# Will this change to a Trainium2 kernel pass its check?

The kernel runs 3 model parts in a row (beit, dsv2, gptneo) on the 8 cores of one Trainium2 chip. It is written with Tile and Bass and kept as a source tree under src/, which a build step joins into one file. The check builds it, runs it in the instruction-level simulator with the race detector on, and compares the outputs with a reference. The source before the change passes.

## The change

~~~diff
--- a/src/beit/finish.py
+++ b/src/beit/finish.py
@@ -15,5 +15,5 @@
     sb, (group, own) = env.sb, place(t)
     every = sb["dsv2.hT"][:, :, :, own] if group == 0 else sb["beit.y0_all"][:]
     to = env.outs[0][t * 128 : (t + 1) * 128, :]
-    return output.rows(env, every, sb[f"beit.y_flat{t % 2}"], sb[f"beit.y_rows{t % 2}"], to)
+    return output.rows(env, every, sb[f"beit.y_flat{t}"], sb[f"beit.y_rows{t}"], to)
 
--- a/src/beit/plan.py
+++ b/src/beit/plan.py
@@ -29,12 +29,12 @@
     Buf("beit.w_down", (MT, D), BF, "start", "dsv2.hand"),
     *(Buf(f"beit.part{t}", (D,), BF, "beit.ffn", "dsv2.hand") for t in range(TT)),
     *(Buf(f"beit.yT{g}", (KT, (b - a) * SHARE), BF, "beit.ffn", "dsv2.experts") for g, (a, b) in enumerate(GROUPS)),
-    *(Buf(f"beit.y_flat{i}", (KT, 128), BF, "dsv2.experts", "neo.cache") for i in range(2)),
-    *(Buf(f"beit.y_rows{i}", (D,), BF, "dsv2.experts", "neo.cache") for i in range(2)),
+    *(Buf(f"beit.y_flat{t}", (KT, 128), BF, "dsv2.attention", "dsv2.norm") for t in range(TT)),
+    *(Buf(f"beit.y_rows{t}", (D,), BF, "dsv2.attention", "dsv2.norm") for t in range(TT)),
     Buf("beit.mix_all", (TT, 128), BF, "beit.qkv", "dsv2.hand"),
     *(Buf(f"beit.h2T_all{t}", (8, KT, SHARE), BF, "beit.qkv", "dsv2.hand") for t in range(TT)),
     Buf("beit.parts", (TT, D), BF, "beit.qkv", "dsv2.hand"),
-    Buf("beit.y0_all", (8, KT, SHARE), BF, "dsv2.attention", "dsv2.experts"),
+    Buf("beit.y0_all", (8, KT, SHARE), BF, "dsv2.attention", "dsv2.norm"),
 ]
 LANDING_LATE = ("beit.y0_all",)
 LANDING = ("beit.mix_all", *(f"beit.h2T_all{t}" for t in range(TT)), "beit.parts")
--- a/src/common/output.py
+++ b/src/common/output.py
@@ -7,10 +7,12 @@
     nc.vector.tensor_copy(order[:, :, :half], every[:, :, :half])
     nc.scalar.copy(order[:, :, half:], every[:, :, half:])
     yield
-    for j in range(0, blocks, 8):
+    yield from turned(env, lambda j: flat[:, j, :], out, to)
+def turned(env, columns, out, to):
+    for j in range(0, out.shape[1] // 128, 8):
         ps = env.ps.take(TURN, (8, 128), BF)
         for i in range(8):
-            nc.tensor.transpose(ps[:, i, :], flat[:, j + i, :], env.k["eye"])
+            env.nc.tensor.transpose(ps[:, i, :], columns(j + i), env.k["eye"])
         env.evac.copy(out[:, j * 128 : (j + 8) * 128], ps[:].rearrange("p j f -> p (j f)"))
         yield
     env.store(to, out[:])
--- a/src/dsv2/finish.py
+++ b/src/dsv2/finish.py
@@ -4,11 +4,13 @@
 def run(env, a):
     nc, sb, y = env.nc, env.sb, env.sb[f"dsv2.yT{a}"]
     ps = reduce.columns(env, sb["dsv2.parts"][:, a], KT)
-    nc.vector.tensor_tensor(y[:], ps[:], sb["dsv2.x2T"][:, a], ALU.add)
-    env.ex.gather(sb[f"dsv2.y_all{a}"][:], y[:], "R p j t -> S p R j t")
+    nc.vector.tensor_tensor(y[:].rearrange("p t j -> p j t"), ps[:], sb["dsv2.x2T"][:, a], ALU.add)
+    env.ex.gather(everyone(env, a), y[:], "R p t j -> S p R t j")
     yield
+def everyone(env, a):
+    return env.sb[f"dsv2.h2T_all{a}"][:].rearrange("p r j t -> p r (j t)").rearrange("p r (t j) -> p r t j", j=KT)
 def rows(env, a):
-    sb = env.sb
     to = env.outs[1][a * 128 : (a + 1) * 128, :]
-    return output.rows(env, sb[f"dsv2.y_all{a}"][:], sb[f"dsv2.y_flat{a}"], sb[f"dsv2.y_rows{a % 2}"], to)
+    tokens = everyone(env, a).rearrange("p r t j -> p (r t) j")
+    return output.turned(env, lambda j: tokens[:, :, j], env.sb[f"dsv2.y_rows{a % 2}"], to)
 
--- a/src/dsv2/plan.py
+++ b/src/dsv2/plan.py
@@ -40,17 +40,15 @@
     *(Buf(f"dsv2.{n}{i}", (128,), BF, "dsv2.experts", "neo.attention") for n in ("silu", "lifted") for i in range(3)),
     *(Buf(f"dsv2.hid{a}", (MT, 128), BF, "dsv2.experts", "neo.last" if a == 1 else LAST[a]) for a in range(TT)),
     Buf("dsv2.w_down", (MT, D), BF, "dsv2.experts", "neo.attention"),
-    *(Buf(f"dsv2.yT{a}", (KT, SHARE), BF, "dsv2.experts", "end") for a in range(TT)),
-    *(Buf(f"dsv2.y_flat{a}", (KT, 128), BF, "neo.last", "end") for a in range(TT)),
+    *(Buf(f"dsv2.yT{a}", (SHARE, KT), BF, "dsv2.experts", "end") for a in range(TT)),
     *(Buf(f"dsv2.y_rows{i}", (D,), BF, "neo.last", "end") for i in range(2)),
-    Buf("dsv2.hT", (8, KH, OWN), BF, "beit.qkv", "dsv2.experts"),
+    Buf("dsv2.hT", (8, KH, OWN), BF, "beit.qkv", "dsv2.norm"),
     Buf("dsv2.latT", (8, BLOCKS, OWN), BF, "beit.qkv", "dsv2.attention"),
-    *(Buf(f"dsv2.y_all{a}", (8, KT, SHARE), BF, "dsv2.attention", "end") for a in range(TT)),
     Buf("dsv2.parts", (TT, D), BF, "dsv2.attention", "end"),
-    *(Buf(f"dsv2.h2T_all{a}", (8, KT, SHARE), BF, "dsv2.attention", LAST[a]) for a in range(TT)),
+    *(Buf(f"dsv2.h2T_all{a}", (8, KT, SHARE), BF, "dsv2.attention", "end") for a in range(TT)),
 ]
 HANDED = ("dsv2.hT", "dsv2.latT")
-LANDING = ("dsv2.parts", *(f"dsv2.y_all{a}" for a in range(TT)), *(f"dsv2.h2T_all{a}" for a in range(TT)))
+LANDING = ("dsv2.parts", *(f"dsv2.h2T_all{a}" for a in range(TT)))
 def loads(env):
     ins = env.ins
     whole = lambda tile: tile[:]
--- a/src/gptneo/norm.py
+++ b/src/gptneo/norm.py
@@ -1,7 +1,8 @@
 from src.common import norms
+from src.dsv2.finish import everyone
 from src.gptneo.config import B, EPS
 def rows_before(env):
-    return env.sb["dsv2.y_all2"][:, 7]
+    return everyone(env, 2)[:, 7].rearrange("p t j -> p j t")
 def run(env):
     env.vec.turn("neo")
     x = rows_before(env)
--- a/src/gptneo/plan.py
+++ b/src/gptneo/plan.py
@@ -7,9 +7,9 @@
     *vectors.bufs("neo", VECTORS, "neo.attention", "dsv2.attention"),
     Buf("neo.k_past", (B, HEADS, DH), BF, "dsv2.experts", "neo.attention"),
     Buf("neo.kT", (HEADS, B, PAST), BF, "neo.attention", "neo.attention"),
-    *(Buf(f"neo.w_{n}", (KT, HEADS * DH), BF, "neo.cache", "neo.attention") for n in "qkv"),
-    Buf("neo.v_past", (B, HEADS, DH), BF, "neo.last", "neo.attention"),
-    Buf("neo.w_o", (HEADS, D), BF, "neo.cache", "neo.attention"),
+    *(Buf(f"neo.w_{n}", (KT, HEADS * DH), BF, "dsv2.experts", "neo.attention") for n in "qkv"),
+    Buf("neo.v_past", (B, HEADS, DH), BF, "dsv2.experts", "neo.attention"),
+    Buf("neo.w_o", (HEADS, D), BF, "dsv2.experts", "neo.attention"),
     Buf("neo.b_o", (QUARTER,), BF, "dsv2.attention", "end"),
     Buf("neo.hT", (KT, B), BF, "neo.cache", "neo.attention"),
     Buf("neo.q", (PAIRS,), BF, "neo.attention", "neo.attention"),
@@ -34,9 +34,9 @@
     cache = lambda ap: ap.rearrange("b h r e -> r b h e")
     out = [load._replace(at="w4") for load in vectors.loads("neo", VECTORS, ins)]
     out += [Load("neo.k_past", whole, cache(ins["gptneo_k_past"][:, :, :, :]), at="w5")]
-    out += [Load(f"neo.w_{n}", whole, blocks(ins[f"gptneo_w_{n}"][:, :])) for n in "qkv"]
-    out.append(Load("neo.v_past", whole, cache(ins["gptneo_v_past"][:, :, :, :])))
-    out.append(Load("neo.w_o", whole, blocks(ins["gptneo_w_o"][:, :])))
+    out += [Load(f"neo.w_{n}", whole, blocks(ins[f"gptneo_w_{n}"][:, :]), at="w5") for n in "qkv"]
+    out.append(Load("neo.v_past", whole, cache(ins["gptneo_v_past"][:, :, :, :]), at="w5"))
+    out.append(Load("neo.w_o", whole, blocks(ins["gptneo_w_o"][:, :]), at="w5"))
     for c in range(4):
         quarter = ins["gptneo_b_o"][c * QUARTER : (c + 1) * QUARTER]
         out.append(Load("neo.b_o", lambda tile, c=c: tile[32 * c : 32 * c + B], quarter.partition_broadcast(B), at="w4"))
--- a/src/schedule.py
+++ b/src/schedule.py
@@ -70,63 +70,70 @@
     env.phase("dsv2.attention")
     landing = [env.sb[n] for n in (*beit_plan.LANDING_LATE, *dsv2_plan.LANDING, *neo_plan.LANDING)]
     with env.ex.open("dsv2", landing, 14):
-        norms_left = second_attention(env)
-        last_attention(env, *experts(env, norms_left))
+        last_attention(env, experts(env, second_attention(env)))
 def second_attention(env):
     stages = (dsv2_query.run, dsv2_lift.run, dsv2_attention.run, dsv2_project.run, dsv2_project.norm)
     Q, L, A, P, N = ([stage(env, a) for a in range(3)] for stage in stages)
+    first = [beit_finish.rows(env, t) for t in range(4)]
+    beit_finish.send_first(env)
+    steps(*first[1:])
     steps(*Q)
     steps(L[0], Q[0], A[0])
     env.stream.issue("w4", env.marks["dsv2.lift"])
-    steps(L[1], A[0], L[2], A[0], Q[2], P[0], A[2], Q[1], A[2], A[1], A[2])
+    steps(L[1], A[0], L[2], A[0], Q[2], P[0], A[2], Q[1], first[1], A[2], A[1], first[2], A[2])
     env.phase("dsv2.norm")
-    steps(N[0], A[1], N[0])
+    steps(first[0], N[0], A[1], N[0])
     env.tc.no_sync_barrier()
-    steps(P[2], A[1], P[1])
+    steps(P[2], first[3], A[1], first[0], P[1])
+    run_all(*first)
     return N
 def experts(env, N):
     stages = (dsv2_experts.up, dsv2_experts.down, dsv2_finish.run)
     U, D, F = ((lambda a, *columns, stage=stage: stage(env, a, *columns)) for stage in stages)
+    barrier = env.tc.no_sync_barrier
     env.phase("dsv2.experts")
     run_all(U(0, range(0, 2)))
     steps(N[2])
-    env.tc.no_sync_barrier()
+    barrier()
     run_all(U(0, range(2, 4)), N[2])
-    env.tc.no_sync_barrier()
+    barrier()
     env.stream.issue("w5", env.marks["dsv2.norm.last"])
-    run_all(U(0, range(4, 7)), N[1])
-    beit_finish.send_first(env)
-    first = [beit_finish.rows(env, t) for t in range(4)]
-    steps(first[1], first[2])
-    run_all(U(2), D(0))
+    run_all(U(0, range(4, 6)))
+    steps(N[1])
+    barrier()
+    run_all(U(0, range(6, 7)), N[1])
+    barrier()
+    run_all(U(2), D(2))
+    dsv2_experts.send(env, 2)
+    run_all(D(0))
     dsv2_experts.send(env, 0)
-    steps(first[1], first[2])
-    steps(first[1], first[2], first[3], first[0])
-    run_all(D(2))
-    dsv2_experts.send(env, 2)
-    run_all(first[3], first[0])
-    env.phase("neo.cache", env.marks["dsv2_up2"])
+    barrier()
+    env.phase("neo.cache")
+    run_all(F(2))
+    barrier()
+    run_all(U(1, range(0, 4)))
+    barrier()
+    norm = neo_norm.run(env)
     run_all(F(0))
-    env.tc.no_sync_barrier()
-    run_all(U(1), F(2))
-    norms.load_tables(env, env.marks["dsv2_up1"])
+    steps(norm, norm)
+    barrier()
+    run_all(U(1, range(4, 7)))
+    barrier()
+    norms.load_tables(env, env.marks["dsv2_up1.last"])
     env.phase("neo.last")
-    second = [dsv2_finish.rows(env, a) for a in range(3)]
-    steps(second[0])
-    run_all(D(1))
+    run_all(norm, D(1))
     dsv2_experts.send(env, 1)
-    return second, F(1)
-def last_attention(env, second, finish):
+    return F(1)
+def last_attention(env, finish):
+    rows = [dsv2_finish.rows(env, a) for a in range(3)]
     env.phase("neo.attention")
-    run_all(second[0])
-    weave(neo_norm.run(env), neo_cache.run(env))
+    run_all(neo_cache.run(env), neo_qkv.run(env))
     attention = neo_attention.run(env)
-    run_all(neo_qkv.run(env))
     steps(attention, attention)
     run_all(finish, attention, neo_project.run(env), neo_finish.base(env))
-    run_all(second[2])
+    run_all(rows[2], rows[0])
     env.tc.no_sync_barrier()
-    run_all(second[1], neo_finish.run(env))
+    run_all(rows[1], neo_finish.run(env))
 def run(env):
     with env.tc.manual_schedule(engines={ENG.PE, ENG.Pool}):
         first_half(env)
~~~

## Review

The change moves finish rows, gptneo weights and gathers among phases and reuses dsv2.h2T_all as a landing tile. How does src/schedule.py open the second half before the change?

~~~text
$ cat -n src/schedule.py | sed -n '1,80p'
1	from src.beit import attention as beit_attention
2	from src.beit import ffn as beit_ffn
3	from src.beit import finish as beit_finish
4	from src.beit import norm as beit_norm
5	from src.beit import plan as beit_plan
6	from src.beit import project as beit_project
7	from src.beit import qkv as beit_qkv
8	from src.beit.config import ORDER
9	from src.common import norms, warm
10	from src.common.order import pipeline, steps, weave
11	from src.common.order import run as run_all
12	from src.common.types import ENG
13	from src.dsv2 import attention as dsv2_attention
14	from src.dsv2 import experts as dsv2_experts
15	from src.dsv2 import finish as dsv2_finish
16	from src.dsv2 import fold as dsv2_fold
17	from src.dsv2 import hand as dsv2_hand
18	from src.dsv2 import lift as dsv2_lift
19	from src.dsv2 import plan as dsv2_plan
20	from src.dsv2 import project as dsv2_project
21	from src.dsv2 import query as dsv2_query
22	from src.gptneo import attention as neo_attention
23	from src.gptneo import cache as neo_cache
24	from src.gptneo import finish as neo_finish
25	from src.gptneo import norm as neo_norm
26	from src.gptneo import plan as neo_plan
27	from src.gptneo import project as neo_project
28	from src.gptneo import qkv as neo_qkv
29	PHASES = [
30	    "start", "beit.qkv", "beit.attention", "beit.ffn", "dsv2.hand", "dsv2.attention", "dsv2.norm",
31	    "dsv2.experts", "neo.cache", "neo.last", "neo.attention", "end",
32	]
33	def first_half(env):
34	    env.phase("start")
35	    norms.load_tables(env)
36	    warm.spin(env, 34)
37	    env.stream.issue("s1")
38	    env.load_own([*beit_plan.own_loads(env), *dsv2_plan.own_loads(env)])
39	    env.stream.issue("s2")
40	    env.stream.issue("small")
41	    env.phase("beit.qkv")
42	    with env.ex.open("beit", [env.sb[n] for n in (*beit_plan.LANDING, *dsv2_plan.HANDED)], 14):
43	        weave(beit_norm.run(env), beit_qkv.run(env))
44	        env.phase("beit.attention")
45	        env.stream.issue("s3")
46	        attention = [beit_attention.run(env, t) for t in ORDER]
47	        next(attention[0])
48	        beit_qkv.values(env)
49	        pipeline(attention)
50	        beit_norm.own(env)
51	        beit_project.fold_bias(env)
52	        warm.spin(env, 6)
53	        run_all(beit_project.run(env, 0), beit_project.run(env, 1))
54	        env.tc.no_sync_barrier()
55	        env.phase("beit.ffn")
56	        env.vec.turn("dsv2")
57	        dsv2_fold.tables(env)
58	        dsv2_fold.run(env)
59	        U = lambda t: beit_ffn.run(env, t)
60	        F = lambda t: beit_finish.run(env, t)
61	        warm.spin(env, 4)
62	        pipeline([U(1), U(2), U(3)])
63	        env.stream.issue("w2", env.marks["beit.up1"])
64	        env.phase("dsv2.hand")
65	        weave(F(1), U(0))
66	        norms.load_tables(env, env.marks["beit.up0.last"])
67	        run_all(F(2), F(3), dsv2_hand.run(env), F(0))
68	        warm.spin(env, 8)
69	def second_half(env):
70	    env.phase("dsv2.attention")
71	    landing = [env.sb[n] for n in (*beit_plan.LANDING_LATE, *dsv2_plan.LANDING, *neo_plan.LANDING)]
72	    with env.ex.open("dsv2", landing, 14):
73	        norms_left = second_attention(env)
74	        last_attention(env, *experts(env, norms_left))
75	def second_attention(env):
76	    stages = (dsv2_query.run, dsv2_lift.run, dsv2_attention.run, dsv2_project.run, dsv2_project.norm)
77	    Q, L, A, P, N = ([stage(env, a) for a in range(3)] for stage in stages)
78	    steps(*Q)
79	    steps(L[0], Q[0], A[0])
80	    env.stream.issue("w4", env.marks["dsv2.lift"])
~~~

The second half opens one exchange named dsv2 over its landing tiles with count 14, and issues stream w4 after mark dsv2.lift. Which files does src hold?

~~~text
$ wc -l src/*
    1 src/NAME
   27 src/beit/attention.py
   25 src/beit/config.py
   25 src/beit/ffn.py
   18 src/beit/finish.py
   25 src/beit/norm.py
   56 src/beit/plan.py
   41 src/beit/project.py
   24 src/beit/qkv.py
  206 src/build.py
   56 src/common/arena.py
   15 src/common/banks.py
   42 src/common/consts.py
   20 src/common/env.py
   17 src/common/evac.py
   25 src/common/exchange.py
    4 src/common/matmul.py
   60 src/common/norms.py
   27 src/common/order.py
   16 src/common/output.py
   62 src/common/pipes.py
    7 src/common/reduce.py
   17 src/common/softmax.py
   64 src/common/stream.py
    6 src/common/turn.py
   12 src/common/types.py
   37 src/common/vectors.py
    6 src/common/warm.py
   24 src/dsv2/attention.py
   16 src/dsv2/config.py
   28 src/dsv2/experts.py
   13 src/dsv2/finish.py
   30 src/dsv2/fold.py
   48 src/dsv2/hand.py
   20 src/dsv2/lift.py
   80 src/dsv2/plan.py
   22 src/dsv2/project.py
   23 src/dsv2/query.py
   31 src/gptneo/attention.py
   12 src/gptneo/cache.py
   10 src/gptneo/config.py
   27 src/gptneo/finish.py
    9 src/gptneo/norm.py
   43 src/gptneo/plan.py
    8 src/gptneo/project.py
   13 src/gptneo/qkv.py
   32 src/main.py
  133 src/schedule.py
 1563 total
~~~

The list names src/common/exchange.py. How does src/dsv2/experts.py name sections, send its products and treat the new column ranges?

~~~text
$ cat -n src/dsv2/experts.py | sed -n '1,28p'
1	from src.common import pipes
2	from src.common.banks import HIGH
3	from src.common.types import ACT
4	from src.dsv2.config import EXPERT, HID, KT, MT
5	SIZES = [min(128, HID - m * 128) for m in range(MT)]
6	def up(env, a, columns=range(MT)):
7	    sb, here, acts = env.sb, slice(a * 128, (a + 1) * 128), env.sb[f"dsv2.h2T_all{a}"]
8	    block = lambda w: lambda m: [(w[:, j, m * 128 : m * 128 + SIZES[m]], acts[:, :, j, :]) for j in range(KT)]
9	    def factors(m):
10	        if m * 128 >= EXPERT:
11	            return None
12	        return sb["dsv2.gate" if m * 128 + SIZES[m] <= EXPERT else "dsv2.gate_mixed"]
13	    weight = lambda m: factors(m) and factors(m)[:, here]
14	    scratch = [(sb[f"dsv2.silu{i}"], sb[f"dsv2.lifted{i}"]) for i in range(3)]
15	    weigh = {f.tensor.name: f for f in map(factors, columns) if f}.values()
16	    hid, gate, lift = sb[f"dsv2.hid{a}"], sb["dsv2.w_gate"], sb["dsv2.w_up"]
17	    sizes = {m: SIZES[m] for m in columns}
18	    pipes.gated(
19	        env, f"dsv2_up{a}", hid, sizes, block(gate), block(lift), ACT.Silu, weight, scratch, (acts, gate, lift), weigh
20	    )
21	    yield
22	def down(env, a):
23	    sb, part, hid, w = env.sb, env.sb[f"dsv2.part{a}"], env.sb[f"dsv2.hid{a}"], env.sb["dsv2.w_down"]
24	    pipes.rows(env, f"dsv2_down{a}", part, lambda cols: [(hid[:n, m, :], w[:n, m, cols]) for m, n in enumerate(SIZES)], (hid, w), ring=HIGH)
25	    yield
26	def send(env, a):
27	    sb, part = env.sb, env.sb[f"dsv2.part{a}"]
28	    env.ex.swap(sb["dsv2.parts"][:, a], part[:], "R (S t) n -> S (R t) n")
~~~

How does the exchange set targets and semaphores for gathers and landings?

~~~text
$ cat -n src/common/exchange.py | sed -n '1,25p'
1	from src.common.types import ALL
2	class Exchange:
3	    def __init__(self, tc):
4	        self.tc, self.handle, self.next = tc, None, 0
5	    def open(self, name, landing, count):
6	        return Opened(self, name, [t[:] for t in landing], count)
7	    def _send(self, dst, src, hold=False, **pattern):
8	        sem = self.handle.sems[self.next]
9	        self.next += 1
10	        with self.tc.high_priority():
11	            inc = self.handle.remote_dma_broadcast_einops(dst, src, remote_sem=sem, **pattern)
12	        return self.handle.wait_inc(sem, inc, acquire=[dst], block_collective=hold)
13	    def gather(self, dst, src, pattern, hold=False):
14	        return self._send(dst, src, hold, repeat=pattern)
15	    def swap(self, dst, src, pattern):
16	        return self._send(dst, src, rearrange=pattern)
17	class Opened:
18	    def __init__(self, exchange, name, landing, count):
19	        self.exchange = exchange
20	        self.context = exchange.tc.collective(replica_groups=ALL, shared_outs=landing, sems=count, stream=name)
21	    def __enter__(self):
22	        self.exchange.handle, self.exchange.next = self.context.__enter__(), 0
23	    def __exit__(self, *error):
24	        self.exchange.handle = None
25	        return self.context.__exit__(*error)
~~~

experts.py reads dsv2.h2T_all in up, and exchange.py takes one of the opened semaphores per send and acquires the destination. Hazards named: arena bytes shared by retimed tiles, remote writes of y onto dsv2.h2T_all under readers, the 14 send order, mark and phase waits, PSUM rings. How does arena.py place and order tiles?

~~~text
$ cat -n src/common/arena.py | sed -n '1,56p'
1	from random import Random
2	from typing import NamedTuple
3	from src.common.types import F32, P
4	ALIGN = 64
5	class Buf(NamedTuple):
6	    name: str
7	    shape: tuple
8	    dtype: object
9	    first: str
10	    last: str
11	    rows: int = P
12	    @property
13	    def bytes(self):
14	        n = 4 if self.dtype == F32 else 2
15	        for s in self.shape:
16	            n *= s
17	        return -(-n // ALIGN) * ALIGN
18	def fit(order, spans):
19	    offsets, done = {}, []
20	    for b in order:
21	        lo, hi = spans[b.name]
22	        taken = sorted((offsets[o.name], offsets[o.name] + o.bytes) for o in done if spans[o.name][0] <= hi and lo <= spans[o.name][1])
23	        spot = 0
24	        for start, end in taken:
25	            if spot + b.bytes <= start:
26	                break
27	            spot = max(spot, end)
28	        offsets[b.name] = spot
29	        done.append(b)
30	    return offsets, max(offsets[b.name] + b.bytes for b in order)
31	def place(bufs, stages, tries=60):
32	    at = {name: i for i, name in enumerate(stages)}
33	    spans = {b.name: (at[b.first], at[b.last]) for b in bufs}
34	    assert len(spans) == len(bufs), "two buffers of one name"
35	    assert all(lo <= hi for lo, hi in spans.values()), "a span that ends before it begins"
36	    life = {b.name: spans[b.name][1] - spans[b.name][0] + 1 for b in bufs}
37	    draw, best = Random(1), None
38	    for n in range(tries):
39	        blur = 0 if n < 2 else 1.5
40	        weight = {b.name: b.bytes * (life[b.name] if n else 1) * 2 ** draw.uniform(-blur, blur) for b in bufs}
41	        found = fit(sorted(bufs, key=lambda b: (-weight[b.name], b.name)), spans)
42	        if best is None or found[1] < best[1]:
43	            best = found
44	    return best
45	class Arena:
46	    def __init__(self, pool, bufs, stages):
47	        self.pool, self.bufs, self.made = pool, {b.name: b for b in bufs}, {}
48	        self.offsets, self.used = place(bufs, stages)
49	        self.at, self.now = {name: i for i, name in enumerate(stages)}, 0
50	    def __getitem__(self, name):
51	        b = self.bufs[name]
52	        assert self.at[b.first] <= self.now <= self.at[b.last], f"{name} used outside {b.first}..{b.last}"
53	        if name not in self.made:
54	            label = name.replace(".", "_")
55	            self.made[name] = self.pool.tile([b.rows, *b.shape], b.dtype, name=label, tag=label, offset=self.offsets[name])
56	        return self.made[name]
~~~

How do phases, marks and streams in stream.py gate loads of w5?

~~~text
$ cat -n src/common/stream.py | sed -n '1,64p'
1	from typing import NamedTuple
2	from src.common.order import after
3	RING = 70
4	PIECE = 1024
5	BYTES, LIMIT, SMALL = 1 << 19, 3 << 19, 1 << 16
6	class Load(NamedTuple):
7	    buf: str
8	    dst: object
9	    src: object
10	    queue: str = "sync"
11	    at: str = ""
12	class Piece(NamedTuple):
13	    buf: str
14	    dst: object
15	    src: object
16	    queue: str
17	    bytes: int
18	def cut(load, tile):
19	    dst, n = load.dst(tile), load.src.shape[-1]
20	    k = next(k for k in range(min(n, PIECE), 0, -1) if n % k == 0)
21	    out = []
22	    for c in range(0, n, k):
23	        to, of = dst[..., c : c + k], load.src[..., c : c + k]
24	        rows = max(1, BYTES // (256 * k)) if len(to.shape) == 3 else 1
25	        for j in range(0, to.shape[1], rows) if len(to.shape) == 3 else (None,):
26	            part = slice(j, min(j + rows, to.shape[1])) if j is not None else None
27	            cut_to, cut_of = (to, of) if part is None else (to[:, part], of[:, part])
28	            size = 2
29	            for s in cut_to.shape:
30	                size *= s
31	            out.append(Piece(load.buf, cut_to, cut_of, load.queue, size))
32	    return out
33	class Stream:
34	    def __init__(self, env, loads):
35	        self.env, self.waiting, self.turn = env, {}, 0
36	        self.sems = [env.tc.alloc_semaphore(f"stream{i}") for i in range(RING)]
37	        for load in loads:
38	            self.waiting.setdefault(load.at or env.sb.bufs[load.buf].first, []).append(load)
39	    def issue(self, stage, gate=None):
40	        loads = self.waiting.pop(stage, ())
41	        if not loads:
42	            return
43	        groups = {}
44	        for i, p in enumerate(p for load in loads for p in cut(load, self.env.sb[load.buf])):
45	            groups.setdefault((p.buf, i if p.bytes > SMALL else None), []).append(p)
46	        assert len(groups) <= RING, f"{stage}: {len(groups)} groups"
47	        sems = {key: self.sems[(self.turn + i) % RING] for i, key in enumerate(groups)}
48	        self.turn += len(groups)
49	        done = {(sems[key], 16 * len(pieces)): [self.env.sb[key[0]][:]] for key, pieces in groups.items()}
50	        with self.env.tc.tile_critical(name=f"stream_{stage.replace('.', '_')}", done=done) as section:
51	            self._start(groups, sems, stage.startswith("w"))
52	        if gate is not None:
53	            after(self.env.tc, section, gate)
54	    def _start(self, groups, sems, limit):
55	        nc, flying = self.env.nc, []
56	        for key, pieces in groups.items():
57	            size = sum(p.bytes for p in pieces)
58	            while flying and limit and sum(s for s, _, _ in flying) + size > LIMIT:
59	                _, sem, value = flying.pop(0)
60	                nc.sync.wait_ge(sem, value)
61	            for p in pieces:
62	                getattr(nc, p.queue).dma_start(p.dst, p.src).then_inc(sems[key], 16)
63	            if pieces[0].queue == "sync":
64	                flying.append((size, sems[key], 16 * len(pieces)))
~~~

Which tiles does src/dsv2/plan.py hold, and until which phases?

~~~text
$ cat -n src/dsv2/plan.py | sed -n '1,80p'
1	from src.common import vectors
2	from src.common.arena import Buf
3	from src.common.stream import Load
4	from src.common.types import BF, F32, SHARE
5	from src.dsv2.hand import BLOCKS
6	from src.dsv2.config import D, EXPERT, HEADS, HID, KH, KL, KT, KVW, LIFTW, MT, OWN, QW, SHARED, T, TT, VECTORS
7	LAST = ("dsv2.experts", "neo.cache", "dsv2.experts")
8	BUFS = [
9	    *vectors.bufs("dsv2", VECTORS, "dsv2.experts"),
10	    Buf("dsv2.w_q", (2, KH, QW), BF, "start", "beit.ffn"),
11	    Buf("dsv2.w_kv", (2, KH, KVW), BF, "start", "dsv2.hand"),
12	    Buf("dsv2.wf_q", (KH, QW), BF, "beit.ffn", "dsv2.attention"),
13	    *(Buf(f"dsv2.{n}", (TT, 32), BF, "start", "beit.ffn") for n in ("cos", "sin")),
14	    *(Buf(f"dsv2.{n}_own", (32,), BF, "start", "beit.ffn", OWN) for n in ("cos", "sin")),
15	    Buf("dsv2.wide", (TT, 128), BF, "beit.ffn", "beit.ffn"),
16	    *(Buf(f"dsv2.{n}T", (T,), BF, "beit.ffn", "dsv2.attention") for n in ("cos", "sin")),
17	    *(Buf(f"dsv2.{n}_ownT", (OWN,), BF, "beit.ffn", "dsv2.hand") for n in ("cos", "sin")),
18	    Buf("dsv2.latT_own", (BLOCKS, OWN), BF, "dsv2.hand", "dsv2.attention"),
19	    Buf("dsv2.qT", (HEADS, T), BF, "dsv2.attention", "dsv2.norm"),
20	    Buf("dsv2.q_raw", (T,), BF, "dsv2.attention", "dsv2.norm"),
21	    Buf("dsv2.q_norm", (T,), F32, "dsv2.attention", "dsv2.norm"),
22	    Buf("dsv2.q_sin", (T,), F32, "dsv2.attention", "dsv2.norm"),
23	    Buf("dsv2.q_rotT", (T,), BF, "dsv2.attention", "dsv2.norm"),
24	    Buf("dsv2.w_lift", (KL, LIFTW), BF, "start", "dsv2.attention"),
25	    Buf("dsv2.lat_flat", (KL, T), BF, "dsv2.attention", "dsv2.norm"),
26	    Buf("dsv2.kT", (HEADS, T), BF, "dsv2.attention", "dsv2.norm"),
27	    Buf("dsv2.k_rotT", (T,), BF, "dsv2.attention", "dsv2.norm"),
28	    Buf("dsv2.v", (TT, 256), BF, "dsv2.attention", "dsv2.norm"),
29	    *(Buf(f"dsv2.p{i}", (T,), BF, "dsv2.attention", "dsv2.norm") for i in range(4)),
30	    *(Buf(f"dsv2.pT{i}", (HEADS, TT, 128), BF, "dsv2.attention", "dsv2.norm") for i in range(2)),
31	    Buf("dsv2.mixT", (TT, HEADS, 128), BF, "dsv2.attention", "dsv2.norm"),
32	    Buf("dsv2.w_o", (2, D), BF, "start", "dsv2.norm"),
33	    *(Buf(f"dsv2.part{a}", (D,), BF, "dsv2.attention", "neo.attention") for a in range(TT)),
34	    Buf("dsv2.x2T", (TT, KT, SHARE), F32, "dsv2.norm", "end"),
35	    Buf("dsv2.h2T", (TT, KT, SHARE), BF, "dsv2.norm", "dsv2.experts"),
36	    Buf("dsv2.gate", (T,), BF, "start", "neo.cache"),
37	    Buf("dsv2.gate_mixed", (T,), BF, "start", "neo.cache"),
38	    Buf("dsv2.w_gate", (KT, HID), BF, "start", "neo.cache"),
39	    Buf("dsv2.w_up", (KT, HID), BF, "beit.ffn", "neo.cache"),
40	    *(Buf(f"dsv2.{n}{i}", (128,), BF, "dsv2.experts", "neo.attention") for n in ("silu", "lifted") for i in range(3)),
41	    *(Buf(f"dsv2.hid{a}", (MT, 128), BF, "dsv2.experts", "neo.last" if a == 1 else LAST[a]) for a in range(TT)),
42	    Buf("dsv2.w_down", (MT, D), BF, "dsv2.experts", "neo.attention"),
43	    *(Buf(f"dsv2.yT{a}", (KT, SHARE), BF, "dsv2.experts", "end") for a in range(TT)),
44	    *(Buf(f"dsv2.y_flat{a}", (KT, 128), BF, "neo.last", "end") for a in range(TT)),
45	    *(Buf(f"dsv2.y_rows{i}", (D,), BF, "neo.last", "end") for i in range(2)),
46	    Buf("dsv2.hT", (8, KH, OWN), BF, "beit.qkv", "dsv2.experts"),
47	    Buf("dsv2.latT", (8, BLOCKS, OWN), BF, "beit.qkv", "dsv2.attention"),
48	    *(Buf(f"dsv2.y_all{a}", (8, KT, SHARE), BF, "dsv2.attention", "end") for a in range(TT)),
49	    Buf("dsv2.parts", (TT, D), BF, "dsv2.attention", "end"),
50	    *(Buf(f"dsv2.h2T_all{a}", (8, KT, SHARE), BF, "dsv2.attention", LAST[a]) for a in range(TT)),
51	]
52	HANDED = ("dsv2.hT", "dsv2.latT")
53	LANDING = ("dsv2.parts", *(f"dsv2.y_all{a}" for a in range(TT)), *(f"dsv2.h2T_all{a}" for a in range(TT)))
54	def loads(env):
55	    ins = env.ins
56	    whole = lambda tile: tile[:]
57	    blocks = lambda ap: ap.rearrange("(j p) n -> p j n", p=128)
58	    halves = lambda ap: ap.rearrange("(h j p) n -> p h j n", h=2, p=128)
59	    out = vectors.loads("dsv2", VECTORS, ins)
60	    out += [Load(f"dsv2.{n}", whole, ins[f"dsv2_{n}"][:, :].rearrange("(a p) c -> p a c", p=128)) for n in ("cos", "sin")]
61	    out += [Load(f"dsv2.w_{n}", lambda tile, h=h: tile[:, h], halves(ins[f"dsv2_w_{n}"][:, :])[:, h], at=at) for n, at in (("kv", "s1"), ("q", "s2")) for h in (0, 1)]
62	    out.append(Load("dsv2.w_lift", whole, blocks(ins["dsv2_w_lift"][:, :]), at="w2"))
63	    out.append(Load("dsv2.w_o", whole, blocks(ins["dsv2_w_o"][:, :]), at="w2"))
64	    gates = ins["dsv2_gates"][:, :].rearrange("t x -> (t x)")
65	    out.append(Load("dsv2.gate", whole, gates.partition_broadcast(128)))
66	    out.append(Load("dsv2.gate_mixed", lambda tile: tile[:64, :], gates.partition_broadcast(64)))
67	    for n, shared, windows in (("gate", "sg", (("s3", 0, 13), ("w2", 13, 16))), ("up", "su", (("w2", 0, 5), ("w4", 5, 16)))):
68	        for at, a, b in windows:
69	            for cols, src in ((slice(0, EXPERT), ins[f"dsv2_w_{n}"][0]), (slice(EXPERT, HID), ins[f"dsv2_w_{shared}"][:, :])):
70	                dst = lambda tile, a=a, b=b, cols=cols: tile[:, a:b, cols]
71	                out.append(Load(f"dsv2.w_{n}", dst, blocks(src)[:, a:b, :], at=at))
72	    down, shared, full = ins["dsv2_w_down"][0], ins["dsv2_w_sd"][:, :], EXPERT // 128
73	    late = {"at": "w5"}
74	    out.append(Load("dsv2.w_down", lambda tile: tile[:, :full, :], blocks(down[: full * 128]), **late))
75	    out.append(Load("dsv2.w_down", lambda tile: tile[:64, full, :], down[full * 128 :], **late))
76	    out.append(Load("dsv2.w_down", lambda tile: tile[64:, full, :], shared[:64], **late))
77	    out.append(Load("dsv2.w_down", lambda tile: tile[: SHARED - 64, full + 1, :], shared[64:], **late))
78	    return [load._replace(at=load.at or "small") for load in out]
79	def own_loads(env):
80	    return [(f"dsv2.{n}_own", TT, env.ins[f"dsv2_{n}"][:, :].rearrange("(a s t) c -> s a t c", a=TT, s=8)) for n in ("cos", "sin")]
~~~

Which tiles and loads does src/gptneo/plan.py hold?

~~~text
$ cat -n src/gptneo/plan.py | sed -n '1,43p'
1	from src.common import vectors
2	from src.common.arena import Buf
3	from src.common.stream import Load
4	from src.common.types import BF, F32
5	from src.gptneo.config import B, D, DH, HEADS, KT, PAIRS, PAST, QUARTER, VECTORS
6	BUFS = [
7	    *vectors.bufs("neo", VECTORS, "neo.attention", "dsv2.attention"),
8	    Buf("neo.k_past", (B, HEADS, DH), BF, "dsv2.experts", "neo.attention"),
9	    Buf("neo.kT", (HEADS, B, PAST), BF, "neo.attention", "neo.attention"),
10	    *(Buf(f"neo.w_{n}", (KT, HEADS * DH), BF, "neo.cache", "neo.attention") for n in "qkv"),
11	    Buf("neo.v_past", (B, HEADS, DH), BF, "neo.last", "neo.attention"),
12	    Buf("neo.w_o", (HEADS, D), BF, "neo.cache", "neo.attention"),
13	    Buf("neo.b_o", (QUARTER,), BF, "dsv2.attention", "end"),
14	    Buf("neo.hT", (KT, B), BF, "neo.cache", "neo.attention"),
15	    Buf("neo.q", (PAIRS,), BF, "neo.attention", "neo.attention"),
16	    Buf("neo.kv", (2, PAIRS), F32, "neo.attention", "neo.attention"),
17	    Buf("neo.qk", (PAIRS,), F32, "neo.attention", "neo.attention"),
18	    Buf("neo.s", (PAIRS,), F32, "neo.attention", "neo.attention"),
19	    Buf("neo.p", (PAST + 1,), F32, "neo.attention", "neo.attention", PAIRS),
20	    Buf("neo.p_new", (PAIRS,), BF, "neo.attention", "neo.attention", PAIRS),
21	    Buf("neo.pT", (PAIRS,), BF, "neo.attention", "neo.attention"),
22	    Buf("neo.new", (PAIRS,), F32, "neo.attention", "neo.attention"),
23	    Buf("neo.mixT", (PAIRS,), BF, "neo.attention", "neo.attention"),
24	    Buf("neo.part", (D,), BF, "neo.attention", "end", B),
25	    Buf("neo.base", (QUARTER,), F32, "neo.attention", "end"),
26	    Buf("neo.y", (QUARTER,), BF, "neo.attention", "end"),
27	    Buf("neo.parts", (D,), BF, "dsv2.attention", "end"),
28	]
29	LANDING = ("neo.parts",)
30	def loads(env):
31	    ins = env.ins
32	    whole = lambda tile: tile[:]
33	    blocks = lambda ap: ap.rearrange("(j p) n -> p j n", p=128)
34	    cache = lambda ap: ap.rearrange("b h r e -> r b h e")
35	    out = [load._replace(at="w4") for load in vectors.loads("neo", VECTORS, ins)]
36	    out += [Load("neo.k_past", whole, cache(ins["gptneo_k_past"][:, :, :, :]), at="w5")]
37	    out += [Load(f"neo.w_{n}", whole, blocks(ins[f"gptneo_w_{n}"][:, :])) for n in "qkv"]
38	    out.append(Load("neo.v_past", whole, cache(ins["gptneo_v_past"][:, :, :, :])))
39	    out.append(Load("neo.w_o", whole, blocks(ins["gptneo_w_o"][:, :])))
40	    for c in range(4):
41	        quarter = ins["gptneo_b_o"][c * QUARTER : (c + 1) * QUARTER]
42	        out.append(Load("neo.b_o", lambda tile, c=c: tile[32 * c : 32 * c + B], quarter.partition_broadcast(B), at="w4"))
43	    return out
~~~

arena.py asserts each tile's phase window and places by offsets; stream.py groups w5 loads on a ring of 70 semaphores. The change puts neo weights and dsv2.w_down in one stream. What sizes and limits do the constants set?

~~~text
$ grep -rnE '^[A-Z][A-Z_0-9]*(, [A-Z_0-9]+)* = |^    [a-z].*(pool|Arena|used|limit|Banks)' src
src/gptneo/config.py:2:B, D, HEADS, DH, PAST = 16, 2048, 2, 128, 128
src/gptneo/config.py:3:KT, QUARTER = D // 128, D // 4
src/gptneo/config.py:4:PAIRS = HEADS * B
src/gptneo/config.py:5:EPS, SCALE = 1e-5, 0.0884
src/gptneo/config.py:6:SPEC = {
src/gptneo/config.py:10:VECTORS = [("g_a", "gptneo_g_a", KT), ("b_a", "gptneo_b_a", KT)]
src/gptneo/plan.py:6:BUFS = [
src/gptneo/plan.py:29:LANDING = ("neo.parts",)
src/schedule.py:29:PHASES = [
src/common/arena.py:4:ALIGN = 64
src/common/arena.py:46:    def __init__(self, pool, bufs, stages):
src/common/banks.py:2:BANK = 2048
src/common/banks.py:3:WIDE = (0, 1, 2, 7)
src/common/banks.py:4:TURN = (3, 4)
src/common/banks.py:5:HIGH = (3, 4, 5, 6)
src/common/banks.py:6:SMALL = (5, 6)
src/common/banks.py:8:    def __init__(self, pool):
src/common/stream.py:3:RING = 70
src/common/stream.py:4:PIECE = 1024
src/common/stream.py:5:BYTES, LIMIT, SMALL = 1 << 19, 3 << 19, 1 << 16
src/common/stream.py:54:    def _start(self, groups, sems, limit):
src/common/order.py:2:SYNC, LATER = (
src/common/consts.py:3:COLS = {"eye": P, "flip": P, "turn": P, "mask": P, "ones": P, "mean": P, "fold": 32, "twin": P, "twin_turn": P}
src/common/consts.py:4:NEVER = -(2.0**100)
src/common/consts.py:5:BUFS = [
src/common/pipes.py:3:SETS = 3
src/common/pipes.py:38:    for used in (banks, scratch):
src/common/types.py:2:BF = mybir.dt.bfloat16
src/common/types.py:3:F32 = mybir.dt.float32
src/common/types.py:4:ACT = mybir.ActivationFunctionType
src/common/types.py:5:ALU = mybir.AluOpType
src/common/types.py:6:AX = mybir.AxisListType
src/common/types.py:7:ENG = mybir.EngineType
src/common/types.py:8:P = 128
src/common/types.py:9:CORES = 8
src/common/types.py:10:ALL = [list(range(CORES))]
src/common/types.py:11:SHARE = P // CORES
src/common/types.py:12:WAY8 = ("core_a", "core_b", "hbm")
src/common/norms.py:5:CHUNK = 512
src/beit/config.py:2:T, D, FF = 512, 1024, 4096 // 8
(76 lines in all)
~~~

What are the model sizes in dsv2/config.py?

~~~text
$ grep -rnE = src/dsv2/config.py
2:T, D, HALF = 384, 2048, 1024
3:HEADS, NOPE, ROPE, DV, LORA = 2, 128, 64, 128, 512
4:QW, KVW, LIFTW = HEADS * (NOPE + ROPE), LORA + ROPE, HEADS * (NOPE + DV)
5:EXPERT, SHARED = 704, 176
6:HID = EXPERT + SHARED
7:TT, KH, KT, KL, MT = T // 128, HALF // 128, D // 128, LORA // 128, 7
8:OWN = 48
9:EPS = 1e-6
10:SCALE = 0.093819419
11:SPEC = {
16:VECTORS = [("g_a", "dsv2_g_a", 2 * KH), ("g_c", "dsv2_g_c", KL), ("g_m", "dsv2_g_m", KT)]
~~~

What SBUF bytes per partition do the docs give as usable?

~~~text
$ grep -rnE '(SBUF.*([0-9]{3} ?Ki?B|[0-9]{6})|done=|block_collective|tile_critical|never (read|written|accessed)|offset=)' docs
(library or docs, not printed)
~~~

docs/SKILL.md gives 224 KiB of SBUF a partition. Rows now interleave with attention on ring TURN. Which banks does src/dsv2/query.py hold across yields, and does it alter dsv2.hT in place before the moved rows read it?

~~~text
$ cat -n src/dsv2/query.py | sed -n '1,23p'
1	from src.common.banks import SMALL, TURN
2	from src.common.matmul import accumulate
3	from src.common.types import ALU, SHARE
4	from src.dsv2.config import HEADS, KH
5	from src.dsv2.hand import NORM
6	def run(env, a):
7	    nc, sb, w = env.nc, env.sb, env.sb["dsv2.wf_q"]
8	    here, own = slice(a * 128, (a + 1) * 128), slice(a * SHARE, (a + 1) * SHARE)
9	    raw, norm, turned_sin = (sb[f"dsv2.{n}"][:, here] for n in ("q_raw", "q_norm", "q_sin"))
10	    ps = env.ps.take(TURN if a < 2 else SMALL, (HEADS + 1, 128))
11	    for m in (HEADS, 0, 1):
12	        accumulate(nc, ps[:, m, :], [(w[:, j, m * 128 : (m + 1) * 128], sb["dsv2.hT"][:, :, j, own]) for j in range(KH)])
13	    yield
14	    parts = sb["dsv2.latT"][:, :, :, own]
15	    nc.vector.tensor_tensor(norm.rearrange("p (r t) -> p r t", r=8), parts[:, :, NORM, :], parts[:, :, NORM + 1, :], ALU.add)
16	    nc.vector.tensor_tensor(raw, ps[:, HEADS, :], norm, ALU.mult)
17	    turned = env.ps.take(SMALL, (128,))
18	    nc.tensor.matmul(turned[:], lhsT=env.k["turn"], rhs=raw, start=True, stop=True)
19	    nc.vector.tensor_tensor(sb["dsv2.qT"][:, :, here], ps[:, :HEADS, :], norm.unsqueeze(1).to_broadcast([128, HEADS, 128]), ALU.mult)
20	    nc.vector.tensor_tensor(raw, raw, sb["dsv2.cosT"][:, here], ALU.mult)
21	    nc.vector.tensor_tensor(turned_sin, turned[:], sb["dsv2.sinT"][:, here], ALU.mult)
22	    nc.vector.tensor_tensor(sb["dsv2.q_rotT"][:, here], turned_sin, raw, ALU.add)
23	    yield
~~~

Query and output close their TURN bank before the moved rows take one: query 1 ends just before first[1]. How does the check of the changed kernel end?

## Verdict

1. The change drops dsv2.y_all and dsv2.y_flat, gathers y into dsv2.h2T_all, moves the beit rows into attention, loads the neo weights in w5 and splits U(1).
2. Remote overwrite of h2T_all: separate y_all bytes guarded it before. Now F(a) reduces dsv2.parts, filled by each core's send after D(a). D(a) reads the hid that U(a) wrote from h2T_all (experts.py 6 to 28), and both U(1) parts precede D(1). The data chain orders the readers.
3. Memory: the printed dsv2.experts tiles sum to about 192 kB a partition, below the 224 KiB in SKILL.md. The constants add little; small and work pools were not summed, so a margin is likely, not proven.
4. PSUM: Q[1] keeps a TURN bank across a yield (query.py 10 to 19), but its second step stands ahead of first[1]. output.turned frees its bank within one step.
5. Streams: w5 has about 22 groups against RING 70. The list order in plan.py is kept, but neo.v_past, formerly issued with neo.last, now goes ahead of neo.w_o. Sends stay 14, in one order on each core.
6. Layout: y is (t j) on both sides.
7. Phase windows cover each moved access. Heaviest risk is step 2; it holds, so the kernel likely passes.

Forecast: passes.

## The check

~~~text
tile_stack_beit_dsv2_gptneo.py: 46 modules, 1414 lines
Relative error of output 0 in the simulator: 3.436e-03
Relative error of output 1 in the simulator: 5.898e-03
Relative error of output 2 in the simulator: 6.364e-03
1 passed
~~~

## What the pass rests on

The changed kernel passes, with relative errors 3.436e-03, 5.898e-03 and 6.364e-03 for outputs 0, 1 and 2. Query 1 holds a bank until its second step, just ahead of first[1]. Which ring does turn.py take, and how often?

~~~text
$ cat -n src/common/turn.py | sed -n '1,6p'
1	from src.common.banks import TURN
2	def blocks(env, x, count):
3	    ps = env.ps.take(TURN, (count, 128))
4	    for r in range(count):
5	        env.nc.tensor.matmul(ps[:, r, :], lhsT=x[:, r * 128 : (r + 1) * 128], rhs=env.k["eye"], start=True, stop=True)
6	    return ps
~~~

Which banks does src/dsv2/lift.py take between the steps of query 1?

~~~text
$ cat -n src/dsv2/lift.py | sed -n '1,20p'
1	from src.common.banks import WIDE
2	from src.common.matmul import accumulate
3	from src.common.types import SHARE
4	from src.dsv2.config import DV, HEADS, KL
5	from src.dsv2.hand import KEY
6	def run(env, a):
7	    nc, sb = env.nc, env.sb
8	    here, own = slice(a * 128, (a + 1) * 128), slice(a * SHARE, (a + 1) * SHARE)
9	    flat, lat = sb["dsv2.lat_flat"][:, :, here], sb["dsv2.latT"][:, :, :, own]
10	    w = sb["dsv2.w_lift"][:].rearrange("p j (h c) -> p j h c", h=HEADS)
11	    env.mark("dsv2.lift", nc.vector.tensor_copy(flat.rearrange("p j (r t) -> p r j t", r=8), lat[:, :, :KL, :]))
12	    nc.scalar.copy(sb["dsv2.k_rotT"][:, here].rearrange("p (r t) -> p r t", r=8), lat[:, :, KEY, :])
13	    ps = env.ps.take(WIDE, (HEADS, 128))
14	    for h in range(HEADS):
15	        accumulate(nc, ps[:, h, :], [(w[:, j, h, :DV], flat[:, j, :]) for j in range(KL)])
16	    nc.scalar.copy(sb["dsv2.kT"][:, :, here], ps[:])
17	    ps = env.ps.take(WIDE, (HEADS * DV,))
18	    accumulate(nc, ps[:], [(flat[:, j, :], w[:, j, :, DV:]) for j in range(KL)])
19	    nc.scalar.copy(sb["dsv2.v"][:, a, :], ps[:])
20	    yield
~~~

turn.py takes TURN once per call, and lift.py takes WIDE alone. The last reads of query 1's bank are vector operations. What does lib/concourse/open_sends.py check of two sends onto the same bytes?

~~~text
$ grep -rnE '(def |class |"""|#|raise|Error|warn)' lib/concourse/open_sends.py
(library or docs, not printed)
~~~

open_sends.py concerns descriptor ring resets, not two landings on the same bytes. The reused landing buffers remain the decisive choice. How does the check end when tile 2's outputs land on dsv2.h2T_all1, before U(1) has read it?

Outputs of tile a land in dsv2.h2T_all{a}. A core gathers them only after dsv2.parts has arrived from each core's D(a), and D(a) follows the last read of that buffer in U(a). The patch rotates the buffers: tile 2's outputs then land in dsv2.h2T_all1, whose reads in U(1) come after F(2). The sender has no proof that the N[1] gather has arrived or been read on the other cores, so remote writes meet unordered accesses. For the rotations 0 to 2 and 1 to 0, U(2) and U(0) precede those sends.

~~~diff
--- a/src/dsv2/finish.py
+++ b/src/dsv2/finish.py
@@ -8,7 +8,7 @@
     env.ex.gather(everyone(env, a), y[:], "R p t j -> S p R t j")
     yield
 def everyone(env, a):
-    return env.sb[f"dsv2.h2T_all{a}"][:].rearrange("p r j t -> p r (j t)").rearrange("p r (t j) -> p r t j", j=KT)
+    return env.sb[f"dsv2.h2T_all{(2, 0, 1)[a]}"][:].rearrange("p r j t -> p r (j t)").rearrange("p r (t j) -> p r t j", j=KT)
 def rows(env, a):
     to = env.outs[1][a * 128 : (a + 1) * 128, :]
     tokens = everyone(env, a).rearrange("p r t j -> p (r t) j")
~~~

A data race: the race detector likely raises RaceCondition on dsv2_h2T_all1, between the remote gather of tile 2's outputs and either the N[1] gather or the matmul reads of dsv2_up1.

~~~text
tile_stack_beit_dsv2_gptneo.py: 46 modules, 1414 lines
E   concourse.bass_interp.WorkerRaceCondition: Worker process crashed during simulation: 1 (exit code 1), 2 (exit code 1), 3 (exit code 1), 4 (exit code 1), 5 (exit code 1), 6 (exit code 1), 8 (exit code 1)
E   Worker 1 raised bass_rust.RaceCondition: Multi-core race on dsv2_h2T_all1_1465: prior op issued by core 5, current op issued by core 5 (detected on core 0)
E   WRITE(dsv2_h2T_all1_1465) without proper synchronization with prior op WRITE(dsv2_h2T_all1_1465) that updates collective_6_88 to 28, but this WRITE only waited on collective_6_88 >= 16.
E   Prior Instruction I-2460 :  PL RemoteDMABroadcastHostgenTriggerAnt wait:S[DVE_88]>=195 out=[dt.bfloat16@dsv2_h2T_all1_1465_set:[[2048, 128], [1, 2048]]] in=[dt.bfloat16@dsv2_h2T_1882_set+256:[[768, 128], [1, 256]]] contiguous_bytes=512 remote_sem=186 remote_sem_name=collective_6_88 local_sem_update=SyncUpdate(sync_type='semaphore', id=208, ant_name='DMAHOSTGEN2_88', update_mode='sem-add-imm', update_value=16, update_reg=None) src_stride_d=0 src_stride_i=262144 src_stride_j=0 dst_stride_s=512 dst_stride_i=262144 dst_stride_j=0 dim_i=128 dim_j=1 dst_shared=False cce=0 cce_dtype=0 replica_group_size=8 port_peer_only=False  layer=timed_kernel
E   Current Instruction I-2875 :  PL RemoteDMABroadcastHostgenTriggerAnt wait:S[DVE_88]>=196 out=[dt.bfloat16@dsv2_h2T_all1_1465_set:[[2048, 128], [1, 2048]]] in=[dt.bfloat16@dsv2_yT2_2856_set:[[256, 128], [1, 256]]] contiguous_bytes=512 remote_sem=189 remote_sem_name=collective_9_88 local_sem_update=SyncUpdate(sync_type='semaphore', id=207, ant_name='DMAHOSTGEN1_88', update_mode='sem-add-imm', update_value=16, update_reg=None) src_stride_d=0 src_stride_i=262144 src_stride_j=0 dst_stride_s=512 dst_stride_i=262144 dst_stride_j=0 dim_i=128 dim_j=1 dst_shared=False cce=0 cce_dtype=0 replica_group_size=8 port_peer_only=False  layer=timed_kernel
E   Prior WRITE AP: PhysicalAccessPattern(ap=[[2048, 128], [1, 256]], offset=1280, dtype=dt.bfloat16, dynamic_ap_info=None, memref='dsv2_h2T_all1_1465', memsetref='dsv2_h2T_all1_1465_set', shape_register=None, bass_ap=None)
E   Current WRITE AP: PhysicalAccessPattern(ap=[[2048, 128], [1, 256]], offset=1280, dtype=dt.bfloat16, dynamic_ap_info=None, memref='dsv2_h2T_all1_1465', memsetref='dsv2_h2T_all1_1465_set', shape_register=None, bass_ap=None)
E   Shadow view of prior WRITE:1680
E   Shadow view of current WRITE:1680
E   Prior Instruction Traceback:
E     File "test_sim_stack_beit_dsv2_gptneo.py", line 1161, in test_tile_stack_beit_dsv2_gptneo
E       _rtest()
E     File "test_sim_stack_beit_dsv2_gptneo.py", line 867, in test_tile_stack_beit_dsv2_gptneo
E       _ret = tile_stack_beit_dsv2_gptneo_kernel(tc, ins, outs)
E     File "src/main.py:32, in tile_stack_beit_dsv2_gptneo_kernel
E       schedule__run(env)
E     File "src/schedule.py:140, in schedule__run
E       schedule__second_half(env)
E     File "src/schedule.py:73, in schedule__second_half
E       schedule__last_attention(env, schedule__experts(env, schedule__second_attention(env)))
E     File "src/schedule.py:104, in schedule__experts
E       common_order__run(U(0, range(6, 7)), N[1])
E     File "src/common/order.py:9, in common_order__run
E       for _ in thread:
E     File "src/dsv2/project.py:22, in dsv2_project__norm
E       env.ex.gather(sb[f"dsv2.h2T_all{a}"][:], sb["dsv2.h2T"][:, a], "R p j t -> S p R j t")
E     File "src/common/exchange.py:14, in gather
E       return self._send(dst, src, hold, repeat=pattern)
E     File "src/common/exchange.py:11, in _send
E       inc = self.handle.remote_dma_broadcast_einops(dst, src, remote_sem=sem, **pattern)
E     File "concourse/tile.py", line 989, in remote_dma_broadcast_einops
E     File "concourse/bass.py", line 830, in remote_dma_broadcast_einops
E   Current Instruction Traceback:
E     File "test_sim_stack_beit_dsv2_gptneo.py", line 1161, in test_tile_stack_beit_dsv2_gptneo
E       _rtest()
E     File "test_sim_stack_beit_dsv2_gptneo.py", line 867, in test_tile_stack_beit_dsv2_gptneo
E       _ret = tile_stack_beit_dsv2_gptneo_kernel(tc, ins, outs)
E     File "src/main.py:32, in tile_stack_beit_dsv2_gptneo_kernel
...
E       trigger = self.tc.nc.gpsimd.remote_dma_broadcast_einops(
E     File "concourse/bass.py", line 830, in remote_dma_broadcast_einops
E   (The other workers' errors are in this exception's `raised`, and on stderr.)
1 failed
~~~

## Why

In src/dsv2/finish.py the outputs of tile a land in dsv2.h2T_all{a}, which first received the gather from src/dsv2/project.py. F(a) reduces dsv2.parts, filled by sends after D(a), and D(a) reads the dsv2.hid{a} that U(a) computed from dsv2.h2T_all{a}. With tile 2 redirected to dsv2.h2T_all1 ahead of U(1), the run raised RaceCondition on core 0: core 5's earlier gather takes collective_6_88 to 28, and its second write had waited only for 16. The rotation moved all three tiles, and the runs do not isolate the reads in U(a), the PSUM banks or the moved loads. In these runs a second gather onto a dsv2.h2T_all tile held where its data came from results computed from the first, and tile 2's gather onto dsv2.h2T_all1, without that chain, raced.

Read before the verdict: src/schedule.py:1-80, src/dsv2/experts.py:1-28, src/common/exchange.py:1-25, src/common/arena.py:1-56, src/common/stream.py:1-64, src/dsv2/plan.py:1-80, src/gptneo/plan.py:1-43, src/dsv2/query.py:1-23.
